# Will this change to a Trainium2 kernel pass its check?

The kernel runs 3 model parts in a row (gemma1b, dsv2, olmo1) on the 8 cores of one Trainium2 chip. It is written with Tile and Bass and kept as a source tree under src/, which a build step joins into one file. The check builds it, runs it in the instruction-level simulator with the race detector on, and compares the outputs with a reference. The source before the change passes.

## The change

~~~diff
--- a/src/schedule.py
+++ b/src/schedule.py
@@ -174,10 +174,10 @@
     d_attend.mix(k, 0, 1, 7)
     finish.rows(k, 0, (4, 5))
     lift_half(k, 1, (4, 5, 0, 1))
-    stream_for_mlp(k, 2)
     k.m["kT free"] = k.m["up done", 2]
     for chunk, free in ((0, k.m["query", 1, 1]), (1, k.m["query", 1, 1]), (2, [k.m["kn", 1, 1], k.m["d_v", 1]])):
         o_inputs.load_keys(k, chunk, free)
+    stream_for_mlp(k, 2)
     d_attend.scores(k, 1, 0, 4)
     d_attend.scores(k, 1, 1, 5)
     d_attend.softmax(k, 1, (4, 5))
@@ -189,17 +189,17 @@
     d_attend.mix(k, 1, 1, 7)
     d_out.w_o(k, 0, 4)
     d_out.residual(k, 0, 4)
-    turn_keys(k, (0, 1), 0)
+    warm(k, 3, 0)
     d_out.send(k, 0, 2)
-    turn_keys(k, (0, 1), 1, 2, 3)
+    turn_keys(k, (0, 1), 0, 1, 2)
     d_out.w_o(k, 1, 5)
     stream_for_mlp(k, 3)
     for chunk in (3, 4, 5):
         o_inputs.load_keys(k, chunk, k.m["d_out", 1] if chunk == 3 else k.m["keys read", chunk - 4])
     d_out.residual(k, 1, 5)
-    turn_keys(k, (6, 7), 4)
+    warm(k, 3, 0)
     d_out.send(k, 1, 2)
-    turn_keys(k, (6, 7), 5)
+    turn_keys(k, (6, 7), 3, 4, 5)
     finish.rows(k, 1, (2, 3))
     o_project.prepare(k)
     d_mlp.zero_rows(k)
~~~

## Review

The diff moves stream_for_mlp(k, 2) below the load_keys loop and regroups the turn_keys calls, with warm(k, 3, 0) in two of their places. This read of src/schedule.py around both hunks asks what these helpers do, and what stands before and after the moved calls.

~~~text
$ cat -n src/schedule.py | sed -n '130,209p'
130	    act_tables.use(k, "exp")
131	def queries(k, g, banks):
132	    for part, bank in zip((2, 0, 1), banks):
133	        project.query_tile(k, g, part, bank)
134	    project.rotate_queries(k, g, banks[0])
135	def lift_half(k, g, banks):
136	    a, b, c, d = banks
137	    lift.latent_squares(k, g)
138	    lift.keys(k, g, 0, a)
139	    lift.keys(k, g, 1, b)
140	    lift.latent_scales(k, g, c)
141	    lift.values(k, g, d)
142	    lift.scale_keys(k, g, 0, a)
143	    lift.scale_keys(k, g, 1, b)
144	def turn_keys(k, banks, *halves):
145	    for n in halves:
146	        o_keys.turn_half(k, n // 2, n % 2, banks[n % 2], n % 2 == 1)
147	def stream_for_mlp(k, part):
148	    if part == 0:
149	        for k0 in (4, 8):
150	            d_inputs.load_up(k, "gate", k0, k0 + 4, k.m["y", 0])
151	    elif part == 1:
152	        for name, k0 in (("gate", 12), ("up", 0), ("up", 4), ("up", 8), ("up", 12)):
153	            d_inputs.load_up(k, name, k0, k0 + 4, k.m["kvT", 0])
154	    elif part == 2:
155	        d_inputs.load_down(k, range(3), k.m["d_mix", 0])
156	    else:
157	        d_inputs.load_down(k, (3, 4, 5), k.m["xg", 0])
158	def dsv2_attention(k):
159	    project.latents(k, 0, 4)
160	    project.rotate_keys(k, 0, 3)
161	    queries(k, 0, (5, 6, 7))
162	    gemma1b_down(k, 2)
163	    stream_for_mlp(k, 1)
164	    lift_half(k, 0, (4, 5, 2, 3))
165	    d_attend.scores(k, 0, 0, 6)
166	    d_attend.scores(k, 0, 1, 7)
167	    d_attend.softmax(k, 0, (6, 7))
168	    project.latents(k, 1, 4)
169	    project.rotate_keys(k, 1, 3)
170	    queries(k, 1, (5, 0, 1))
171	    d_attend.turn_probs(k, 0, 0, 2)
172	    d_attend.turn_probs(k, 0, 1, 3)
173	    d_attend.mix(k, 0, 0, 6)
174	    d_attend.mix(k, 0, 1, 7)
175	    finish.rows(k, 0, (4, 5))
176	    lift_half(k, 1, (4, 5, 0, 1))
177	    stream_for_mlp(k, 2)
178	    k.m["kT free"] = k.m["up done", 2]
179	    for chunk, free in ((0, k.m["query", 1, 1]), (1, k.m["query", 1, 1]), (2, [k.m["kn", 1, 1], k.m["d_v", 1]])):
180	        o_inputs.load_keys(k, chunk, free)
181	    d_attend.scores(k, 1, 0, 4)
182	    d_attend.scores(k, 1, 1, 5)
183	    d_attend.softmax(k, 1, (4, 5))
184	    finish.start(k, 2, 0)
185	    finish.end(k, 2, 1)
186	    d_attend.turn_probs(k, 1, 0, 2)
187	    d_attend.turn_probs(k, 1, 1, 3)
188	    d_attend.mix(k, 1, 0, 6)
189	    d_attend.mix(k, 1, 1, 7)
190	    d_out.w_o(k, 0, 4)
191	    d_out.residual(k, 0, 4)
192	    turn_keys(k, (0, 1), 0)
193	    d_out.send(k, 0, 2)
194	    turn_keys(k, (0, 1), 1, 2, 3)
195	    d_out.w_o(k, 1, 5)
196	    stream_for_mlp(k, 3)
197	    for chunk in (3, 4, 5):
198	        o_inputs.load_keys(k, chunk, k.m["d_out", 1] if chunk == 3 else k.m["keys read", chunk - 4])
199	    d_out.residual(k, 1, 5)
200	    turn_keys(k, (6, 7), 4)
201	    d_out.send(k, 1, 2)
202	    turn_keys(k, (6, 7), 5)
203	    finish.rows(k, 1, (2, 3))
204	    o_project.prepare(k)
205	    d_mlp.zero_rows(k)
206	def stream_for_olmo1(k):
207	    for i in range(3):
208	        for k0 in (0, 8):
209	            o_inputs.load_projection(k, i, k0, k0 + 8, ())
~~~

Lines 144-146 show that turn_keys calls o_keys.turn_half with half n, bank banks[n % 2] and a flag for odd n; lines 179-180 show load_keys with marks to wait for. From the alias o_keys and the module name olmo1 likely behind it, this asks in src/olmo1/keys.py what turn_half waits for, reads and increments.

~~~text
$ cat -n src/olmo1/keys.py | sed -n '1,60p'
1	from src.common.ops import act_copy, copy, turn
2	from src.olmo1.config import CHUNK, PLACES
3	def turn_half(k, chunk, part, bank, on_act):
4	    sb = k.sb
5	    k.pe.wait(k.m["keys", chunk], k.banks.free[bank])
6	    for i in range(8):
7	        t = turn(k, k.banks.turn(bank, 128, 128, 128 * i), sb["o_keys"][:, chunk % PLACES, 8 * part + i, :], k.c["ident"], mark=i == 7)
8	    k.m["keys read", chunk] = t
9	    pair = CHUNK * chunk + 8 * part
10	    out, src = sb["o_kT"][:, pair : pair + 8, :].rearrange("p a s -> p (a s)"), k.banks.turn(bank, 128, 1024)
11	    lane = k.act if on_act else k.dve
12	    lane.wait(t, k.m["kT free"])
13	    e = k.banks.free[bank] = act_copy(k, out, src) if on_act else copy(k.dve, out, src)
14	    k.m.setdefault("o_kT", []).append(e)
~~~

From the name load_keys in the diff, this asks where load_keys, load_down and warm are defined and called, and who sets or reads the marks keys read, kT free and d_out.

~~~text
$ grep -rnE 'def load_keys|def load_down|def warm|warm\(|load_down\(|load_keys\(|keys read|kT free|"d_out"|def turn_half|"kT"' src
src/olmo1/inputs.py:3:def load_keys(k, chunk, after):
src/olmo1/keys.py:3:def turn_half(k, chunk, part, bank, on_act):
src/olmo1/keys.py:8:    k.m["keys read", chunk] = t
src/olmo1/keys.py:12:    lane.wait(t, k.m["kT free"])
src/gemma1b/inputs.py:26:def load_down(k, k0, k1, after=()):
src/gemma1b/plan.py:12:             ("kT", [128, 2, 384], BF), ("qT", [128, 2, 192], BF), ("v", [128, 3, 256], BF), ("t1", [128, 2, 256], F32),
src/gemma1b/attend.py:7:    k.pe.wait(k.m["kT"], k.m["qT"][a], k.m["own"], k.banks.free[bank])
src/gemma1b/attend.py:11:        t = mm(k, s, sb["qT"][:, half, 128 * a : 128 * a + n], sb["kT"][:, half, :], False, half == 1, mark=half == 1)
src/schedule.py:31:    warm(k, 12, 7)
src/schedule.py:78:    warm(k, 8, 5)
src/schedule.py:83:        warm(k, 4, 5)
src/schedule.py:88:    inputs.load_down(k, 0, 3, k.m["hT", 0])
src/schedule.py:89:    inputs.load_down(k, 3, 7)
src/schedule.py:155:        d_inputs.load_down(k, range(3), k.m["d_mix", 0])
src/schedule.py:157:        d_inputs.load_down(k, (3, 4, 5), k.m["xg", 0])
src/schedule.py:178:    k.m["kT free"] = k.m["up done", 2]
src/schedule.py:180:        o_inputs.load_keys(k, chunk, free)
src/schedule.py:198:        o_inputs.load_keys(k, chunk, k.m["d_out", 1] if chunk == 3 else k.m["keys read", chunk - 4])
src/schedule.py:210:    o_inputs.load_values(k, 2, k.m["keys read", 2])
src/schedule.py:224:    o_inputs.load_values(k, 3, k.m["keys read", 3])
src/schedule.py:234:        o_inputs.load_values(k, part, k.m["keys read", part + 4])
src/common/warm.py:2:def warm(k, n, bank):
src/dsv2/inputs.py:30:def load_down(k, hidden, after):
src/dsv2/out.py:13:            k.m["d_out", g] = mm(k, k.banks.acc(bank, 128, 128, 128 * m), sb["d_wo"][:, j, 128 * m : 128 * m + 128],
src/dsv2/out.py:18:    dve.wait(k.m["d_out", g], k.m["gains"])
~~~

Line 8 of src/olmo1/keys.py sets keys read per chunk to the latest half's last turn, and the changed order puts half 3, chunk 1 part 1, after load_keys(5). Both of the grep's definitions of load_keys and turn_half lie in src/olmo1. From line 198 of src/schedule.py, this asks which place, queue and wait load_keys uses.

~~~text
$ cat -n src/olmo1/inputs.py | sed -n '1,40p'
1	from src.common.stream import tiles
2	from src.olmo1.config import CHUNK, PLACES
3	def load_keys(k, chunk, after):
4	    h, b = divmod(CHUNK * chunk, 48)
5	    k.m["keys", chunk] = k.stream.load(k.sb["o_keys"][:, chunk % PLACES], k.ins["olmo1_k_past"][b : b + CHUNK, h, :, :].rearrange("b s e -> s b e"), after)
6	def load_projection(k, i, k0, k1, after):
7	    out, name = k.sb["o_w"][:, k0:k1, 256 * i : 256 * i + 256], "qkv"[i]
8	    k.m.setdefault(("o_w", i), []).append(k.stream.load(out, tiles(k.ins[f"olmo1_w_{name}"], k0, k1), after))
9	def load_values(k, part, after):
10	    h, b = divmod(CHUNK * part, 48)
11	    out = k.sb["o_v0"][:, CHUNK * part : CHUNK * part + CHUNK, :] if part < 4 else k.sb[f"o_v{part - 3}"][:]
12	    k.m.setdefault("o_v", []).append(k.stream.load(out, k.ins["olmo1_v_past"][b : b + CHUNK, h, :, :].rearrange("b s e -> s b e"), after))
13	def load_wo(k, after):
14	    k.m["o_wo"] = k.stream.load(k.sb["o_wo"][:], tiles(k.ins["olmo1_w_o"], 0, 16), after)
~~~

Line 7 of src/olmo1/keys.py takes chunk % PLACES as the slot, with PLACES imported from src/olmo1/config.py. This asks what PLACES and CHUNK are, where o_keys and o_kT are placed, and where acc and turn are defined.

~~~text
$ grep -rnE 'PLACES|CHUNK\b|o_keys|o_kT|def turn\b|def turn\(|def mm\(|def act_copy|def load\(|def acc\(' src
src/olmo1/config.py:3:CHUNK, PLACES = 16, 4
src/olmo1/inputs.py:2:from src.olmo1.config import CHUNK, PLACES
src/olmo1/inputs.py:4:    h, b = divmod(CHUNK * chunk, 48)
src/olmo1/inputs.py:5:    k.m["keys", chunk] = k.stream.load(k.sb["o_keys"][:, chunk % PLACES], k.ins["olmo1_k_past"][b : b + CHUNK, h, :, :].rearrange("b s e -> s b e"), after)
src/olmo1/inputs.py:10:    h, b = divmod(CHUNK * part, 48)
src/olmo1/inputs.py:11:    out = k.sb["o_v0"][:, CHUNK * part : CHUNK * part + CHUNK, :] if part < 4 else k.sb[f"o_v{part - 3}"][:]
src/olmo1/inputs.py:12:    k.m.setdefault("o_v", []).append(k.stream.load(out, k.ins["olmo1_v_past"][b : b + CHUNK, h, :, :].rearrange("b s e -> s b e"), after))
src/olmo1/plan.py:4:    row("B", 0, ("o_kT", [128, 96, 128], BF), ("o_w", [128, 16, 768], BF))
src/olmo1/plan.py:6:    row("C", 0, ("o_keys", [128, 4, 16, 128], BF))
src/olmo1/attend.py:5:    k.pe.wait(k.m["o_q"], k.m["o_kT"], k.banks.free[bank] if first == 0 else None)
src/olmo1/attend.py:7:        k.m["o_S"] = mm(k, k.banks.acc(bank, 128, 1, pair), k.sb["o_kT"][:, pair, :], k.sb["o_q"][:, pair : pair + 1], True, True, mark=pair == last - 1)
src/olmo1/keys.py:2:from src.olmo1.config import CHUNK, PLACES
src/olmo1/keys.py:7:        t = turn(k, k.banks.turn(bank, 128, 128, 128 * i), sb["o_keys"][:, chunk % PLACES, 8 * part + i, :], k.c["ident"], mark=i == 7)
src/olmo1/keys.py:9:    pair = CHUNK * chunk + 8 * part
src/olmo1/keys.py:10:    out, src = sb["o_kT"][:, pair : pair + 8, :].rearrange("p a s -> p (a s)"), k.banks.turn(bank, 128, 1024)
src/olmo1/keys.py:14:    k.m.setdefault("o_kT", []).append(e)
src/schedule.py:11:from src.olmo1 import keys as o_keys
src/schedule.py:146:        o_keys.turn_half(k, n // 2, n % 2, banks[n % 2], n % 2 == 1)
src/common/banks.py:7:    def acc(self, b, n, cols, first=0):
src/common/banks.py:9:    def turn(self, b, n, cols, first=0):
src/common/stream.py:8:    def load(self, out, in_, after=()):
src/common/consts.py:27:    def load(self, out, in_):
src/common/ops.py:2:def mm(k, out, lhsT, rhs, start, stop, mark=False):
src/common/ops.py:5:def turn(k, out, in_, ident, mark=False):
src/common/ops.py:11:def act_copy(k, out, in_, scale=1.0):
src/build.py:158:def load(name):
~~~

PLACES is 4 and chunk 5 goes to place 5 % 4 = 1 in src/olmo1/inputs.py line 5, after keys read of chunk 1. Chunk 1's half 3 is turned later in the changed order. From that call to k.stream.load, this asks in src/common/stream.py what queue and semaphore the load uses and how it waits.

~~~text
$ cat -n src/common/stream.py | sed -n '1,40p'
1	from src.common.lanes import Mark
2	def tiles(dram, k0, k1, p=128):
3	    return dram[p * k0 : p * k1, :].rearrange("(k p) c -> p k c", p=p)
4	class Stream:
5	    def __init__(self, k, depth=16):
6	        self.k, self.depth, self.count = k, depth, 0
7	        self.ring = [k.tc.alloc_semaphore(f"stream{i}") for i in range(depth)]
8	    def load(self, out, in_, after=()):
9	        sp = self.k.sp
10	        sp.wait(after)
11	        turn, slot = divmod(self.count, self.depth)
12	        self.count += 1
13	        if turn:
14	            sp.wait(Mark(self.ring[slot], 16 * turn))
15	        sp.eng.dma_start(out=out, in_=in_).then_inc(self.ring[slot], 16)
16	        return Mark(self.ring[slot], 16 * (turn + 1))
~~~

src/common/stream.py line 8 holds the load that load_keys calls. The moved stream_for_mlp(k, 2) also goes through load_down in src/dsv2/inputs.py line 30, named by the grep; this asks where it writes, on which queue, and which free mark it waits for.

~~~text
$ cat -n src/dsv2/inputs.py | sed -n '1,45p'
1	import concourse.bass as bass
2	from src.common.consts import Batch
3	from src.common.kit import BF
4	from src.common.stream import tiles
5	from src.dsv2.config import FF, HIDDEN, PAD
6	def load_small(k):
7	    batch = Batch(k, k.pool, "dsv2_small")
8	    for name in ("cos", "sin"):
9	        batch.load(k.sb.tiny(f"d_{name}", [128, 2, 32], BF)[:], k.ins[f"dsv2_{name}"].rearrange("(i p) c -> p i c", p=128))
10	    k.m["dsv2_small"] = batch.mark()
11	def load_kv(k, after=()):
12	    kv, raw = tiles(k.ins["dsv2_w_kv"], 0, 16), k.sb["d_wkv_raw"]
13	    k.m["d_wkv_raw"] = [k.stream.load(raw[:, :, 0:128], kv[:, :, bass.ds((k.sp_pid // 2) * 128, 128)], after),
14	                        k.stream.load(raw[:, :, 128:192], kv[:, :, 512:576])]
15	def load_tiles(k, name, k0, k1, after=()):
16	    out = {"w_q": "d_wq_raw", "w_lift": "d_lift", "w_o": "d_wo"}[name]
17	    k.m.setdefault(("loaded", out), []).append(k.stream.load(k.sb[out][:, k0:k1, :], tiles(k.ins[f"dsv2_{name}"], k0, k1), after))
18	def load_up(k, name, k0, k1, after):
19	    out = k.sb[f"d_{name}"][:, FF * k0 : FF * k1].rearrange("p (k c) -> p k c", c=FF)
20	    k.m.setdefault(f"d_{name}", []).append(k.stream.load(out, tiles(k.ins[f"dsv2_w_{name}"], k0, k1), after))
21	def pad(k, after):
22	    k.pool.wait(after)
23	    for name in ("d_gate", "d_up"):
24	        k.m["d_pad"] = k.pool.done(k.nc.gpsimd.memset(k.sb[name][:, 16 * FF : 16 * FF + PAD], 0.0))
25	def zero_down(k, after):
26	    k.pool.wait(after)
27	    for rows in (slice(32, 64), slice(64, 128)):
28	        k.pool.wait(k.pool.last)
29	        k.m["d_down zeros"] = k.pool.done(k.nc.gpsimd.memset(k.sb["d_down"][rows, 5, :], 0.0))
30	def load_down(k, hidden, after):
31	    for j in hidden:
32	        rows = 128 if j < 5 else HIDDEN[5][1]
33	        src = k.ins["dsv2_w_down"][128 * j : 128 * j + rows, :]
34	        k.m.setdefault("d_down", []).append(k.stream.load(k.sb["d_down"][0:rows, j, :], src, [after, k.m["d_down zeros"]]))
~~~

The diff puts warm(k, 3, 0) on bank 0 where turn_keys stood, and the grep named src/common/warm.py line 2 as its definition. This asks which bank it writes, whether it waits for the bank's release and whether it records a new one.

~~~text
$ cat -n src/common/warm.py | sed -n '1,20p'
1	from src.common.ops import mm
2	def warm(k, n, bank):
3	    k.pe.wait(k.m["ones"], k.banks.free[bank])
4	    ones = k.sb["ones"][:]
5	    for _ in range(n):
6	        t = mm(k, k.banks.acc(bank, 128, 512), ones, ones.unsqueeze(1).to_broadcast([128, 4, 128]), True, True, mark=_ == n - 1)
7	    k.banks.free[bank] = t
~~~

The grep named src/olmo1/plan.py line 6 as placing o_keys in row C from 0. This asks in src/dsv2/out.py, which line 13 of the grep showed setting the mark d_out, what w_o, residual and send do on the PE and the other engines between the half turns.

~~~text
$ cat -n src/dsv2/out.py | sed -n '1,60p'
1	import concourse.bass as bass
2	from src.common.kit import ALU, F32, I32, X
3	from src.common.norms import over_tokens, squares
4	from src.common.ops import copy, mm, ts, tt
5	from src.dsv2.config import EPS, YT
6	def _cols(g):
7	    return slice(128 * g, 128 * g + 128)
8	def w_o(k, g, bank):
9	    sb = k.sb
10	    k.pe.wait(k.m["d_mix", g], k.m["loaded", "d_wo"], k.banks.free[bank])
11	    for m in (0, 1):
12	        for j in range(16):
13	            k.m["d_out", g] = mm(k, k.banks.acc(bank, 128, 128, 128 * m), sb["d_wo"][:, j, 128 * m : 128 * m + 128],
14	                                 sb[f"d_mix{g}"][:, j // 2, j % 2, :], j == 0, j == 15, mark=j == 15)
15	def residual(k, g, bank):
16	    sb, dve = k.sb, k.dve
17	    shape = lambda a: a.rearrange("p (r o t) -> p r o t", r=8, o=1)
18	    dve.wait(k.m["d_out", g], k.m["gains"])
19	    for m in (0, 1):
20	        x = sb[f"yr{g}"][:, :, bass.ds((k.dve_pid * 2 + m) % YT, 1), :]
21	        a = tt(dve, shape(sb["x2"][:, m, _cols(g)]), shape(k.banks.acc(bank, 128, 128, 128 * m)), x, ALU.add)
22	    k.banks.free[bank] = k.m["x2", g] = a
23	    dve.wait(a)
24	    e = tt(dve, sb["xg_src"][:, g, 0:256].rearrange("p (m t) -> p m t", m=2), sb["x2"][:, :, _cols(g)], over_tokens(k.g["d_m"], 128), ALU.mult)
25	    k.m["xg_src", g] = e
26	    k.m["x2_sq", g] = squares(k, sb["x2"][:, :, _cols(g)], a, sb["x2_sq"][:, :, _cols(g)])
27	def send(k, g, bank):
28	    sb = k.sb
29	    k.pe.wait(k.m["x2_sq", g], k.m["ones"], k.banks.free[bank])
30	    for m in (0, 1):
31	        t = mm(k, k.banks.acc(bank, 128, 1), sb["x2_sq"][:, m, _cols(g)], sb["ones"][:, 0:1], m == 0, m == 1, mark=m == 1)
32	    k.dve.wait(t)
33	    a = k.banks.free[bank] = copy(k.dve, sb["xg_src"].bitcast(F32)[:, g, 128:129], k.banks.acc(bank, 128, 1))
34	    before = [k.m["y0b", 2]] if g else []
35	    k.m["xg", g] = k.exchange.gather(sb[f"xg{g}"].bitcast(I32)[:], sb["xg_src"].bitcast(I32)[:, g, :], "R p c -> S p R c", after=[a, k.m["xg_src", g], *before])
36	def token_scales(k, g, bank):
37	    sb = k.sb
38	    total, scale = sb.tiny(f"x2_total{g}", [128, 1], F32), sb.tiny(f"x2_scale{g}", [128, 1], F32)
39	    k.dve.wait(k.m["xg", g])
40	    parts = sb[f"xg{g}"].bitcast(F32)[:, :, 128:129].rearrange("p r c -> p c r")
41	    a = k.dve.done(k.nc.vector.tensor_reduce(out=total[:], in_=parts, axis=X, op=ALU.add))
42	    k.dve.wait(a)
43	    a = ts(k.dve, total[:], total[:], 1.0 / 2048, ALU.mult, EPS, ALU.add)
44	    k.pool.wait(a, k.pool.last)
45	    a = tt(k.pool, scale[:], total[:], sb["minus_half"][:], ALU.pow)
46	    k.pe.wait(a, k.m["ident_f"], k.banks.free[bank])
47	    t = mm(k, k.banks.acc(bank, 128, 128), scale[:].to_broadcast([128, 128]), sb["ident_f"][:], True, True, mark=True)
48	    k.dve.wait(t)
49	    k.m["r2", g] = k.banks.free[bank] = copy(k.dve, sb["r2"][:, _cols(g)], k.banks.acc(bank, 128, 128))
~~~

The stream shown uses SP waits and a ring semaphore per slot, load_down waits d_mix 0, and warm waits for the bank's release and records one, so bank 0 stays ordered. From Mark in src/common/lanes.py, this asks whether waits and marks are manual counters.

~~~text
$ cat -n src/common/lanes.py | sed -n '1,60p'
1	class Mark:
2	    def __init__(self, sem, value):
3	        self.sem, self.value = sem, value
4	class Lane:
5	    def __init__(self, tc, eng, name):
6	        self.eng, self.name = eng, name
7	        self.sem = tc.alloc_semaphore(f"lane_{name}")
8	        self.count, self.seen = 0, {}
9	    def done(self, inst):
10	        inst.then_inc(self.sem, 1)
11	        self.count += 1
12	        self.last = Mark(self.sem, self.count)
13	        return self.last
14	    def wait(self, *marks):
15	        want = {}
16	        for m in flat(marks):
17	            if m.value > max(want.get(id(m.sem), (0,))[0], self.seen.get(id(m.sem), 0)):
18	                want[id(m.sem)] = (m.value, m.sem)
19	        for key, (value, sem) in want.items():
20	            self.eng.wait_ge(sem, value)
21	            self.seen[key] = value
22	def flat(marks):
23	    for m in marks:
24	        if m is None:
25	            continue
26	        if isinstance(m, (list, tuple)):
27	            yield from flat(m)
28	        else:
29	            yield m
~~~

The SP previously waited d_mix 0 ahead of loads of chunks 0 to 2, and now does not; src/olmo1/plan.py line 6 places o_keys at 0 of row C. From that line, this asks which tiles share row C, and whether the kernel is in a critical block without automatic ordering.

~~~text
$ grep -rnE '"C", |row\(|critical|alloc_sbuf|TileContext|tile_pool|class Kit' src
src/olmo1/plan.py:4:    row("B", 0, ("o_kT", [128, 96, 128], BF), ("o_w", [128, 16, 768], BF))
src/olmo1/plan.py:5:    row("B", 24576 + 8192, ("y2_all", [48, 8, 256], BF))
src/olmo1/plan.py:6:    row("C", 0, ("o_keys", [128, 4, 16, 128], BF))
src/olmo1/plan.py:7:    at = row("C", 0, ("o_v0", [128, 64, 128], BF), ("y1T", [128, 8, 2, 48], BF), ("o_c", [128, 16, 48], BF), ("o_sq", [128, 16, 48], BF),
src/olmo1/plan.py:10:    row("D", 36864, ("o_v1", [128, 16, 128], BF))
src/olmo1/plan.py:11:    at = row("D", 46272, ("o_v2", [128, 16, 128], BF), ("o_wo", [128, 16, 256], BF))
src/olmo1/plan.py:13:    at = row("D", 40960, ("o_e", [96, 128], F32), ("o_p", [96, 128], BF), ("o_pT", [128, 96], BF), ("o_qk", [128, 4, 48], BF),
src/olmo1/plan.py:16:    row("D", 25600, ("o_cg", [128, 16, 48], BF))
src/olmo1/plan.py:17:    row("D", 31232, ("o_s", [128, 96], F32))
src/main.py:24:    with tc.tile_critical(name="all", done=done):
src/main.py:30:    nc.sync.dma_start(out=outs[1][0:128, :], in_=row("y1_all0"))
src/main.py:31:    nc.sync.dma_start(out=outs[2][:, :], in_=row("y2_all"))
src/main.py:32:    nc.sync.dma_start(out=outs[1][128:256, :], in_=row("y1_all1"))
src/gemma1b/plan.py:6:    row("A", 0, ("x_tok", [128, 3, 1152], BF), ("xT", [128, 9, 384], BF), ("w_k", [128, 9, 256], BF), ("w_v", [128, 9, 256], BF),
src/gemma1b/plan.py:8:    row("B", 0, ("w_gate", [128, KT * FF + PAD], BF), ("w_up", [128, KT * FF + PAD], BF), ("w_down", [128, 7, 1152], BF))
src/gemma1b/plan.py:9:    row("C", 22656, ("junk", [128, 3, 1152], BF), ("x48", [48, 1152], BF))
src/gemma1b/plan.py:10:    at = row("D", 0, ("mask", [128, 2, 384], BF), ("cos", [128, 3, 128], BF), ("sin", [128, 3, 128], BF), ("head_gains", [1, 512], BF),
src/gemma1b/plan.py:15:    at = row("D", at, ("mix_src", [128, 8, 2, 24], BF), ("mix", [128, 8, 2, 24], BF), ("cos_q", [128, 2, 128], BF), ("sin_q", [128, 2, 128], BF))
src/gemma1b/plan.py:17:    at = row("D", 32768, ("xo", [128, KT, OWN], BF), ("x1", [128, KT, OWN], F32))
src/gemma1b/plan.py:19:        at = row("D", at, (f"nsq{slot}", [128, KT, EACH], BF), (f"yg{slot}", [128, KT, EACH], F32), (f"x1g{slot}", [128, KT, EACH], F32))
src/gemma1b/plan.py:21:        at = row("D", at, (f"h_src{g}", [128, KT, EACH], BF), (f"yr_src{g}", [128, KT + 2, EACH], BF))
src/gemma1b/plan.py:22:    at = row("D", at, ("y0_tok", [16, 1152], BF))
src/gemma1b/plan.py:25:        row("D", BLOCK * g, (f"hT{g}", [128, 8, KT, EACH], BF), (f"hid{g}", [128, 7, 128], BF), (f"y_src{g}", [128, 8, KT, EACH], BF),
src/gemma1b/plan.py:27:    row("D", BLOCK * 2 + 2304 + 1792, ("gate2", [128, 7, 128], BF))
src/gemma1b/plan.py:28:    row("D", BLOCK * GROUPS, ("act1", [128, 2, 128], BF))
src/common/kit.py:14:class Kit:
src/common/arena.py:10:        nc.alloc_sbuf_tensor("arena", [128, sum(size for _, size in ZONES.values()) // 2], mybir.dt.bfloat16)
src/common/arena.py:18:        self.tensors[name] = self.nc.alloc_sbuf_tensor_at(name, list(shape), dtype, offset=BASE + start + at)
src/common/arena.py:27:    def row(self, zone, at, *items):
src/dsv2/plan.py:5:    row("C", 0, ("d_wq", [128, 9, 384], BF), ("d_wkv", [128, 9, 192], BF), ("d_lift", [128, 4, 512], BF), ("d_wo", [128, 16, 256], BF),
src/dsv2/plan.py:7:    row("C", 27264, ("d_wq_raw", [128, 16, 384], BF), ("d_wkv_raw", [128, 16, 192], BF))
src/dsv2/plan.py:8:    row("A", 0, ("d_gate", [128, 16 * FF + PAD], BF), ("d_up", [128, 16 * FF + PAD], BF))
src/dsv2/plan.py:9:    at = row("D", 43712, *((f"yr{h}", [128, 8, 11, 16], BF) for h in (0, 1)),
src/dsv2/plan.py:12:    at = row("D", at, ("qn", [128, 2, 256], BF), ("q_raw", [128, 256], BF), ("q_rot", [128, 256], BF), ("d_t1", [128, 128], F32),
src/dsv2/plan.py:16:    row("D", 60096, ("x2", [128, 2, 256], F32))
src/dsv2/plan.py:17:    row("D", 0, ("lat_sq0", [128, 4, 128], BF), ("lat_r0", [128, 128], F32), ("d_prob0", [128, 2, 128], F32), ("d_probn0", [128, 2, 128], BF),
src/dsv2/plan.py:19:    row("D", 8704, ("lat_sq1", [128, 4, 128], BF), ("lat_r1", [128, 128], F32), ("d_probn1", [128, 2, 256], BF), ("d_probT1", [128, 2, 256], BF))
src/dsv2/plan.py:20:    row("D", 13312, ("d_mix1", [128, 8, 2, 128], BF))
src/dsv2/plan.py:21:    row("D", 17408, ("xg1", [128, 8, 258], BF), ("d_prob1", [128, 2, 256], F32))
src/dsv2/plan.py:22:    row("D", 27136, ("xg0", [128, 8, 258], BF), ("xg_src", [128, 2, 258], BF))
(46 lines in all)
~~~

src/common/lanes.py uses manual counters: wait_ge on marks, with line 24 of src/main.py opening a critical block. The grep's row C lines show d_wq, d_wkv, d_lift and d_wo in src/dsv2/plan.py line 5. This asks how large these tiles are, where d_down lies, and whether places 0 to 2 of o_keys meet these tiles.

~~~text
$ cat -n src/dsv2/plan.py | sed -n '1,25p'
1	from src.common.kit import BF, F32
2	from src.dsv2.config import FF, GROUPS, PAD
3	def place(k):
4	    row = k.sb.row
5	    row("C", 0, ("d_wq", [128, 9, 384], BF), ("d_wkv", [128, 9, 192], BF), ("d_lift", [128, 4, 512], BF), ("d_wo", [128, 16, 256], BF),
6	        ("d_down", [128, 6, 2048], BF))
7	    row("C", 27264, ("d_wq_raw", [128, 16, 384], BF), ("d_wkv_raw", [128, 16, 192], BF))
8	    row("A", 0, ("d_gate", [128, 16 * FF + PAD], BF), ("d_up", [128, 16 * FF + PAD], BF))
9	    at = row("D", 43712, *((f"yr{h}", [128, 8, 11, 16], BF) for h in (0, 1)),
10	             *((f"kvT{h}", [128, 512], BF) for h in (0, 1)), *((f"kv_src{h}", [128, 64], BF) for h in (0, 1)),
11	             *((f"k_raw{h}", [128, 128], BF) for h in (0, 1)))
12	    at = row("D", at, ("qn", [128, 2, 256], BF), ("q_raw", [128, 256], BF), ("q_rot", [128, 256], BF), ("d_t1", [128, 128], F32),
13	        ("d_t2", [128, 128], F32), ("d_cosT", [128, 256], BF), ("d_sinT", [128, 256], BF), ("d_mix_src", [128, 2, 128], BF),
14	        ("k_rot", [128, 256], BF), ("kn", [128, 2, 256], BF), ("fold", [128, 384], F32))
15	    assert k.sb.at["fold"] == 58304 and at <= 60096
16	    row("D", 60096, ("x2", [128, 2, 256], F32))
17	    row("D", 0, ("lat_sq0", [128, 4, 128], BF), ("lat_r0", [128, 128], F32), ("d_prob0", [128, 2, 128], F32), ("d_probn0", [128, 2, 128], BF),
18	        ("d_probT0", [128, 2, 128], BF), ("d_v", [128, 2, 256], BF), ("d_mix0", [128, 8, 2, 128], BF))
19	    row("D", 8704, ("lat_sq1", [128, 4, 128], BF), ("lat_r1", [128, 128], F32), ("d_probn1", [128, 2, 256], BF), ("d_probT1", [128, 2, 256], BF))
20	    row("D", 13312, ("d_mix1", [128, 8, 2, 128], BF))
21	    row("D", 17408, ("xg1", [128, 8, 258], BF), ("d_prob1", [128, 2, 256], F32))
22	    row("D", 27136, ("xg0", [128, 8, 258], BF), ("xg_src", [128, 2, 258], BF))
23	    row("D", 12288, ("x2_sq", [128, 2, 256], BF))
24	    row("D", 0, ("r2", [128, 256], F32), ("d_a", [128, 6, 128], BF))
25	    row("D", 3584, ("y1_tok", [128, 2, 256], BF), *((f"d_hid{g}", [128, 6, n], BF) for g, (_, n) in enumerate(GROUPS)), ("y1b", [128, 2, 256], BF))
~~~

src/dsv2/plan.py lines 5 and 6 show d_wq, d_wkv, d_lift and d_wo at C from 0, then d_down; with BF at two bytes, 9*384*2 + 9*192*2 + 4*512*2 + 16*256*2 = 22656 bytes precede d_down, while o_keys ends at 4*16*128*2 = 16384. So d_down and o_keys do not meet. Left for the check: does chunk 5's load overwrite place 1 unordered with half 3?

## Verdict

1. The change loads chunks 0 to 2 before d_down parts 0 to 2, puts warm in two places, and turns half 3 (chunk 1, part 1) after load_keys(5) instead of before it.
2. PLACES is 4 (config.py line 3), so chunk 5 is written to place 1 of o_keys, which holds chunk 1 (inputs.py line 5).
3. Before, halves 2 and 3 were both issued when line 198 of schedule.py took "keys read" of chunk 1, so the mark (keys.py line 8) was half 3's last turn.
4. Now the mark is half 2's last turn. The other SP waits ahead of it, xg 0 (line 157), d_out 1 and "keys read" of chunk 0 (line 198), are formed from work issued before half 3; ring waits (stream.py lines 13 and 14) cover earlier loads. Half 3 waits for "keys" of chunk 1 and its bank (keys.py line 5), not for or ahead of the load.
5. Bank 0: warm.py lines 3 and 7 wait and record; closed. d_down keeps its d_mix 0 wait and lies behind o_keys; closed.
6. Open: chunks 0 to 2 lost the d_mix 0 wait ahead on SP. Places 0 to 2 meet d_wq, d_wkv and d_lift; their readers were not opened, though the query, kn and d_v marks likely cover them.
7. Step 4 weighs most: likely a data race on place 1.

Forecast: data race.

## The check

~~~text
tile_stack_gemma1b_dsv2_olmo1.py: 42 modules, 1596 lines
E   concourse.bass_interp.WorkerRaceCondition: Worker process crashed during simulation: 1 (exit code 1), 2 (exit code 1), 4 (exit code 1), 5 (exit code 1), 6 (exit code 1), 7 (exit code 1), 8 (exit code 1)
E   Worker 1 raised bass_rust.RaceCondition: Single-core race (core 0)
E   WRITE(timed_kernel/o_keys_219) without proper synchronization with prior op READ(timed_kernel/o_keys_219) which is PE instruction #1206, but this WRITE is only synchronized with PE instructions through #1198. The current op is SDMA packets on HWDGE queue of SP (qSPDynamicHW) engines 0,1,2,3,4,5,6,7,8,9,10,11,12,13,14,15 (#46 on engine 0).
E   Prior Instruction I-2498 :  PE Matmult out=[dt.bfloat16@bank7_set+256:[[1024, 128], [1, 128]]] in=[dt.bfloat16@timed_kernel/tables_247_set:[[768, 128], [1, 128]], dt.bfloat16@timed_kernel/o_keys_219_set+3328:[[8192, 128], [1, 128]]] start_tensor_calc=True stop_tensor_calc=True is_transpose=True tile_size=(128, 128) tile_position=(0, 0)  layer=timed_kernel
E   Current Instruction I-2477 :  SP DMACopy wait:S[stream14]>=32 out=[dt.bfloat16@timed_kernel/o_keys_219_set+2048:[[8192, 128], [128, 16], [1, 128]]] in=[dt.bfloat16@olmo1_k_past_set+1064960:[[128, 128], [32768, 16], [1, 128]]] queue=qSPDynamicHW mode=Copy oob_is_err=True cce_op=AluOpType.bypass single_packet=False ant_dge_precooked=True  update:S[stream14]+=16 layer=timed_kernel
E   Prior READ AP: PhysicalAccessPattern(ap=[[8192, 128], [1, 128]], offset=3328, dtype=dt.bfloat16, dynamic_ap_info=None, memref='timed_kernel/o_keys_219', memsetref='timed_kernel/o_keys_219_set', shape_register=None, bass_ap=None)
E   Current WRITE AP: PhysicalAccessPattern(ap=[[8192, 128], [128, 16], [1, 128]], offset=2048, dtype=dt.bfloat16, dynamic_ap_info=None, memref='timed_kernel/o_keys_219', memsetref='timed_kernel/o_keys_219_set', shape_register=None, bass_ap=None)
E   Shadow view of prior READ:953
E   Shadow view of current WRITE:1228
E   Prior Instruction Traceback:
E     File "test_sim_stack_gemma1b_dsv2_olmo1.py", line 1161, in test_tile_stack_gemma1b_dsv2_olmo1
E       _rtest()
E     File "test_sim_stack_gemma1b_dsv2_olmo1.py", line 867, in test_tile_stack_gemma1b_dsv2_olmo1
E       _ret = tile_stack_gemma1b_dsv2_olmo1_kernel(tc, ins, outs)
E     File "src/main.py:25, in tile_stack_gemma1b_dsv2_olmo1_kernel
E       schedule__run(k)
E     File "src/schedule.py:280, in schedule__run
E       schedule__dsv2_attention(k)
E     File "src/schedule.py:202, in schedule__dsv2_attention
E       schedule__turn_keys(k, (6, 7), 3, 4, 5)
E     File "src/schedule.py:146, in schedule__turn_keys
E       olmo1_keys__turn_half(k, n // 2, n % 2, banks[n % 2], n % 2 == 1)
E     File "src/olmo1/keys.py:7, in olmo1_keys__turn_half
E       t = common_ops__turn(k, k.banks.turn(bank, 128, 128, 128 * i), sb["o_keys"][:, chunk % olmo1_config__PLACES, 8 * part + i, :], k.c["ident"], mark=i == 7)
E     File "src/common/ops.py:6, in common_ops__turn
E       inst = k.nc.tensor.transpose(out, in_, ident)
E   Current Instruction Traceback:
E     File "test_sim_stack_gemma1b_dsv2_olmo1.py", line 1161, in test_tile_stack_gemma1b_dsv2_olmo1
E       _rtest()
E     File "test_sim_stack_gemma1b_dsv2_olmo1.py", line 867, in test_tile_stack_gemma1b_dsv2_olmo1
E       _ret = tile_stack_gemma1b_dsv2_olmo1_kernel(tc, ins, outs)
E     File "src/main.py:25, in tile_stack_gemma1b_dsv2_olmo1_kernel
E       schedule__run(k)
E     File "src/schedule.py:280, in schedule__run
E       schedule__dsv2_attention(k)
E     File "src/schedule.py:198, in schedule__dsv2_attention
E       olmo1_inputs__load_keys(k, chunk, k.m["d_out", 1] if chunk == 3 else k.m["keys read", chunk - 4])
E     File "src/olmo1/inputs.py:5, in olmo1_inputs__load_keys
E       k.m["keys", chunk] = k.stream.load(k.sb["o_keys"][:, chunk % olmo1_config__PLACES], k.ins["olmo1_k_past"][b : b + olmo1_config__CHUNK, h, :, :].rearrange("b s e -> s b e"), after)
E     File "src/common/stream.py:15, in load
E       sp.eng.dma_start(out=out, in_=in_).then_inc(self.ring[slot], 16)
E   caused by RuntimeError: in instruction I-2477: OpDebugInfo(OpDebugInfoData { op_name: None, tensorizer_id: None, filename: Some("tile_stack_gemma1b_dsv2_olmo1.py"), lineno: Some(144), bass_funcname: Some("common_stream__Stream.load"), kernel_name: Some("test_tile_stack_gemma1b_dsv2_olmo1:timed_kernel"), 
E   (The other workers' errors are in this exception's `raised`, and on stderr.)
1 failed
~~~

## Finding the cause

The check answered with RaceCondition: chunk 5's DMA write from line 198 of src/schedule.py is ordered after PE work only through #1198, while half 3's turn from line 202 reads at #1206. From line 202, this read of the lines after it asks where chunk 5 is first turned, and so how late its load may be issued.

~~~text
$ cat -n src/schedule.py | sed -n '189,240p'
189	    d_attend.mix(k, 1, 1, 7)
190	    d_out.w_o(k, 0, 4)
191	    d_out.residual(k, 0, 4)
192	    warm(k, 3, 0)
193	    d_out.send(k, 0, 2)
194	    turn_keys(k, (0, 1), 0, 1, 2)
195	    d_out.w_o(k, 1, 5)
196	    stream_for_mlp(k, 3)
197	    for chunk in (3, 4, 5):
198	        o_inputs.load_keys(k, chunk, k.m["d_out", 1] if chunk == 3 else k.m["keys read", chunk - 4])
199	    d_out.residual(k, 1, 5)
200	    warm(k, 3, 0)
201	    d_out.send(k, 1, 2)
202	    turn_keys(k, (6, 7), 3, 4, 5)
203	    finish.rows(k, 1, (2, 3))
204	    o_project.prepare(k)
205	    d_mlp.zero_rows(k)
206	def stream_for_olmo1(k):
207	    for i in range(3):
208	        for k0 in (0, 8):
209	            o_inputs.load_projection(k, i, k0, k0 + 8, ())
210	    o_inputs.load_values(k, 2, k.m["keys read", 2])
211	def dsv2_mlp_and_olmo1(k):
212	    up = lambda g, j: d_mlp.up_tile(k, g, j, UP[j % 2])
213	    def down(g, *quads, banks=(0, 1, 2, 3)):
214	        for n in quads:
215	            d_mlp.down(k, g, n // 2, n % 2, banks[n], n % 2 == 1)
216	    act_tables.use(k, "silu")
217	    d_out.token_scales(k, 0, 5)
218	    for j in range(6):
219	        up(0, j)
220	    d_mlp.act(k, 0)
221	    up(1, 0)
222	    down(0, 0, 1, 2, 3, banks=(4, 5, 6, 7))
223	    turn_keys(k, (4, 5), 6, 7)
224	    o_inputs.load_values(k, 3, k.m["keys read", 3])
225	    up(1, 1)
226	    turn_keys(k, (4, 5), 8, 9)
227	    up(1, 2)
228	    d_mlp.finish(k, 0, 6)
229	    o_project.send(k)
230	    finish.rows(k, 2, (4, 5))
231	    up(1, 3)
232	    turn_keys(k, (6, 7), 10, 11)
233	    for part in (0, 1):
234	        o_inputs.load_values(k, part, k.m["keys read", part + 4])
235	    o_inputs.load_wo(k, k.m["y1b", 0])
236	    up(1, 4)
237	    up(1, 5)
238	    d_out.token_scales(k, 1, 4)
239	    d_mlp.act(k, 1)
240	    act_tables.use(k, "exp")
~~~

Lines 223 to 232 show half 6 turned at line 223 and halves 10 and 11, chunk 5, at line 232, so a load of chunk 5 issued just after line 202 still precedes its readers. This run asks whether loading chunk 5 there, after half 3 has recorded its mark, removes the race.

The message names SP's DMA write I-2477 (line 198 of src/schedule.py, o_keys from 2048, place 1) and the PE transpose I-2498 (line 202) reading at 3328, which is 2048 + 128 * (8 + 2): half 3, part 1, i = 2. turn_half stores "keys read" anew for each half (keys.py line 8). The change moved half 3 from line 194 to line 202, so when line 198 takes the mark of chunk 1 for chunk 5's load it gets half 2's last turn. Half 3's turn of i = 2 is #1206; #1198 lies 8 before it (3 matmuls of warm, 2 of send, turns i = 0 to 2) and so is the last matmul of d_out.w_o(k, 1, 5), the mark d_out 1 that SP already awaits for chunk 3's load. Chunk 5 may therefore overwrite pairs of chunk 1 that half 3 has yet to read. The regrouped call at line 194, which ends with half 2, set it off.

~~~diff
--- a/src/schedule.py
+++ b/src/schedule.py
@@ -194,12 +194,13 @@
     turn_keys(k, (0, 1), 0, 1, 2)
     d_out.w_o(k, 1, 5)
     stream_for_mlp(k, 3)
-    for chunk in (3, 4, 5):
-        o_inputs.load_keys(k, chunk, k.m["d_out", 1] if chunk == 3 else k.m["keys read", chunk - 4])
+    for chunk, free in ((3, k.m["d_out", 1]), (4, k.m["keys read", 0])):
+        o_inputs.load_keys(k, chunk, free)
     d_out.residual(k, 1, 5)
     warm(k, 3, 0)
     d_out.send(k, 1, 2)
     turn_keys(k, (6, 7), 3, 4, 5)
+    o_inputs.load_keys(k, 5, k.m["keys read", 1])
     finish.rows(k, 1, (2, 3))
     o_project.prepare(k)
     d_mlp.zero_rows(k)
~~~

The kernel likely passes: chunk 5's load now waits for half 3's last turn, which follows every read of place 1 for chunk 1, and its own turns at line 232 come later. The moved d_down load keeps its wait. The order of waits follows the program order, so a deadlock is unlikely.

~~~text
tile_stack_gemma1b_dsv2_olmo1.py: 42 modules, 1597 lines
Relative error of output 0 in the simulator: 4.993e-03
Relative error of output 1 in the simulator: 6.619e-03
Relative error of output 2 in the simulator: 7.562e-03
1 passed
~~~

The fix was run again with one part left out at a time (lines of the changed kernel):
- src/schedule.py:197: needed; without it: E   concourse.bass_interp.WorkerRaceCondition: Worker process crashed during simulation: 1 (exit code 1), 2 (exit code 1), 3 (exit code 1), 4 (exit code 1), 5 (exit code 1), 6 (exit code 1), 7 (exit c
- src/schedule.py:203: needed; without it: E   KeyError: ('keys', 5)

## Why

In src/olmo1/keys.py, turn_half overwrites a chunk's mark "keys read" with each half's last turn. The change left half 3, the second half of chunk 1, until line 202 of src/schedule.py, after line 198 had taken that mark for chunk 5's load into place 1 of o_keys. The mark then stood at half 2's last turn; SP's wait on d_out 1 for chunk 3 reached further, to the end of w_o(k, 1, 5), but short of half 3. RaceCondition named PE #1198 as covered and half 3's read at #1206 as not. With only chunk 5's load moved behind half 3's turns, the check passed.

In these versions, chunk 5's load held where it took chunk 1's mark after both halves had been turned in program order, and raced where it took it between them.

Read before the verdict: src/schedule.py:130-209, src/olmo1/keys.py:1-60, src/olmo1/inputs.py:1-40, src/common/stream.py:1-40, src/dsv2/inputs.py:1-45, src/common/warm.py:1-20, src/dsv2/out.py:1-60, src/common/lanes.py:1-60, src/dsv2/plan.py:1-25.
